# Will this change to a Trainium2 kernel pass its check?

The kernel runs 3 model parts in a row (gpt2xl, stablelm, starcoder3) on the 8 cores of one Trainium2 chip. It is written with Tile and Bass and kept as a source tree under src/, which a build step joins into one file. The check builds it, runs it in the instruction-level simulator with the race detector on, and compares the outputs with a reference. The source before the change passes.

## The change

~~~diff
--- a/src/common/gemm.py
+++ b/src/common/gemm.py
@@ -1,4 +1,4 @@
-def chain(m, s, out, bank, pairs, *ready, before=None):
+def chain(m, s, out, bank, pairs, *ready):
     m.pe.wait(*ready, *bank.freed)
     n = len(pairs)
     for k, (lhsT, rhs) in enumerate(pairs):
@@ -10,4 +10,16 @@
             seen.add(t.tensor.name)
             s.last(m.pe, t)
     return mark
+def twins(m, s, rows, cols, bank, pairs, *ready):
+    parts = [bank.f32[a:a + rows, 0:cols] for a in (0, 64)]
+    m.pe.wait(*ready, *bank.freed)
+    n = len(pairs)
+    for k, (lhsT, rhs) in enumerate(pairs):
+        inst = m.nc.tensor.matmul(parts[k % 2], lhsT, rhs, start=k < 2, stop=k >= n - 2, tile_position=(0, 64 * (k % 2)))
+    mark, seen = m.pe.tick(inst), set()
+    for t in (bank.f32, *(t for pair in pairs for t in pair)):
+        if t.tensor.name not in seen:
+            seen.add(t.tensor.name)
+            s.last(m.pe, t)
+    return parts, mark
 
--- a/src/common/tables.py
+++ b/src/common/tables.py
@@ -10,7 +10,7 @@
     m.pick = p("pick", "K", 4032, [128, 112])
     m.minus_half = p("minus_half", "K", 1792, [128, 1], F32)
     m.zeros = p("zeros", "K", 1600, [128, 64])
-    m.warm = p("warm", "K", 2304, [128, 1], F32)
+    m.warm = p("warm", "K", 1728, [128, 1], F32)
     m.stage2 = p("stage2", "H", 768, [80, 128])
     m.silu_free = [(), ()]
     m.y0all = [m.nc.dram_tensor(f"y0all{n}", [8, rows, 1600], BF16)[:, :, :] for n, rows in enumerate((32, 64))]
--- a/src/gpt2xl/attention.py
+++ b/src/gpt2xl/attention.py
@@ -8,14 +8,18 @@
         odd, even = m.bank[6 + n % 2], m.bank[6 + (n + 1) % 2]
         if n + 1 < len(UNITS):
             half, slot = UNITS[n + 1]
-            maxes[n + 1] = scores.row_max(m, s, slot, half, m.bank[0:3], ())
+            maxes[n + 1] = scores.row_max(m, s, slot, half, m.bank[0:3], 0)
         if 0 <= n < len(UNITS):
             half, slot = UNITS[n]
             row = scores.max_row(m, s, slot, half, odd, (maxes[n],))
         if 0 <= n - 1 < len(UNITS):
             ph, ps = UNITS[n - 1]
             _, read[n - 1] = scores.mixed(m, s, ps, ph, m.PT[(n - 1) % 2], even, m.rinv[n % 2], probs[n - 1])
+        if n + 1 < len(UNITS) and UNITS[n + 1][0]:
+            half, slot = UNITS[n + 1]
+            maxes[n + 1] = scores.row_max(m, s, slot, half, m.bank[0:3], 1)
         if 0 <= n < len(UNITS):
+            half, slot = UNITS[n]
             probs[n] = scores.probabilities(m, s, slot, half, m.PT[n % 2], m.bank[3:6], row, (read.get(n - 2),))
 def run_a(m, state):
     with section(m, "attend_a") as s:
--- a/src/gpt2xl/front.py
+++ b/src/gpt2xl/front.py
@@ -2,7 +2,7 @@
 from src.common.lines import section
 from src.gpt2xl import config as c
 from src.gpt2xl import loads, norm1, pads, qkv, vectors
-ORDER = "S0 S1 C0 S2 T0 V0 C1 S3 T1 C2 S4 T2 V1 V2 C3 S5 T3 Q00 Q01 C4 T4 K00 K01 C5 T5 V3 V4 Q10 V5 Q11 K10 K11".split()
+ORDER = "S0 S1 C0 S2 T0 V0 C1 S3 T1 C2 S4 T2 V1 V2 C3 S5 T3 C4 Q00 T4 C5 Q01 T5 K00 K01 V3 V4 Q10 V5 Q11 K10 K11".split()
 def start(m):
     m.pid = m.nc.sync.partition_id()
     with section(m, "start") as s:
@@ -48,5 +48,5 @@
                 cols = cols or consts.turned(m, s, m.stage1b, m.cols1, 26, 4, bank, stage)
                 ready = [mark for i in range(3) for mark in turned[3 * b + i]]
                 wt, dst, bias = (m.wq, m.QT, 26) if step[0] == "Q" else (m.wk, m.KTr, 28)
-                qkv.heads(m, s, wt, dst, bias, b, int(step[2]), bank, w[step[0]], cols, *ready)
+                qkv.heads(m, s, wt, dst, bias, b, int(step[2]), bank, cols, w[step[0]], *ready)
 
--- a/src/gpt2xl/plan.py
+++ b/src/gpt2xl/plan.py
@@ -35,7 +35,7 @@
     m.stage1c = p("stage1c", "H", 512, [33, 128])
     m.st = [p(f"st{i}", "K", at, [128, 4, 6], F32) for i, at in enumerate((2304, 2112))]
     m.mv = [p(f"mv{i}", "K", at, [128, 4], F32) for i, at in enumerate((2400, 2208))]
-    m.mx = p("mx", "K", 1760, [128, 3, 2], F32)
+    m.mx = [p(f"mx{i}", "K", at, [128, 3, 2], F32) for i, at in enumerate((1760, 1824))]
     m.negm = p("negm", "K", 2432, [128, c.SLOTS, c.BLOCKS])
     m.rinv = [p(f"rinv{i}", "K", at, [128, 3], F32) for i, at in enumerate((2496, 2240))]
     m.bv = p("bv", "K", 2528, [128, 256])
--- a/src/gpt2xl/qkv.py
+++ b/src/gpt2xl/qkv.py
@@ -2,7 +2,7 @@
 from src.gpt2xl import config as c
 ACT = mybir.ActivationFunctionType
 ALU = mybir.AluOpType
-def heads(m, s, w, dst, bias, half, mt, bank, *ready):
+def heads(m, s, w, dst, bias, half, mt, bank, cols, *ready):
     nc = m.nc
     ps = bank.f32[:, 0:c.HALF]
     m.pe.wait(*ready, *bank.freed)
@@ -10,9 +10,9 @@
         inst = nc.tensor.matmul(ps, w[:, k, 128 * mt:128 * mt + 128], m.hT[half][:, k, :], start=k == 0, stop=k == c.KT - 1)
     mark = m.pe.tick(inst)
     col, t = m.cols1[:, bias + mt:bias + mt + 1], dst[half]
-    m.act.wait(mark, *ready)
+    m.act.wait(mark, cols)
     a = m.act.tick(nc.scalar.activation(t[0:64, 2 * mt, :], ps[0:64, :], ACT.Identity, bias=col[0:64, :]))
-    m.dve.wait(mark, *ready)
+    m.dve.wait(mark, cols)
     d = m.dve.tick(nc.vector.tensor_scalar(t[0:64, 2 * mt + 1, :], ps[64:128, :], col[64:128, :], None, ALU.add))
     bank.freed = (a, d)
     s.last(m.pe, w, bank.f32, m.hT[half])
--- a/src/gpt2xl/scores.py
+++ b/src/gpt2xl/scores.py
@@ -10,26 +10,25 @@
             out.append((i, 0, c.HALF, 0))
         out.append((i, half, 128 * (i + 1), half))
     return out
-def row_max(m, s, slot, half, banks, ready):
-    nc, used = m.nc, 0
-    for i, kh, n, col in pieces(half):
+def row_max(m, s, slot, half, banks, part):
+    nc, todo, mark, mx = m.nc, pieces(half), None, m.mx[slot % 2]
+    for used, (i, kh, n, col) in list(enumerate(todo))[3 * part:3 * part + 3]:
         bank = banks[used % len(banks)]
-        used += 1
-        m.pe.wait(*ready, *bank.freed)
+        m.pe.wait(*bank.freed)
         last = kh == half
         inst = nc.tensor.matmul(bank.f32[:, 0:n], m.QT[half][:, slot, 128 * i:128 * i + 128], m.KTr[kh][:, slot, 0:n], start=True, stop=not last)
         if last:
             inst = nc.tensor.matmul(bank.f32[:, n - 128:n], m.ident, m.mask_qk, start=False, stop=True)
         m.dve.wait(m.pe.tick(inst))
-        out = m.mx[:, i, col:col + 1] if half else m.negm[:, slot, i:i + 1]
+        out = mx[:, i, col:col + 1] if half else m.negm[:, slot, i:i + 1]
         mark = m.dve.tick(nc.vector.tensor_reduce(out, bank.f32[:, 0:n], AX.X, ALU.max, negate=not half))
         bank.freed = (mark,)
         s.last(m.pe, bank.f32, m.QT[half], m.KTr[kh], m.ident, m.mask_qk)
-        s.last(m.dve, bank.f32, m.negm, m.mx)
-    if half:
+        s.last(m.dve, bank.f32, mx if half else m.negm)
+    if half and part:
         m.dve.wait(mark)
-        mark = m.dve.tick(nc.vector.tensor_reduce(m.negm[:, slot, 3:6], m.mx, AX.X, ALU.max, negate=True))
-        s.last(m.dve, m.negm, m.mx)
+        mark = m.dve.tick(nc.vector.tensor_reduce(m.negm[:, slot, 3:6], mx, AX.X, ALU.max, negate=True))
+        s.last(m.dve, m.negm, mx)
     return mark
 def max_row(m, s, slot, half, bank, ready):
     nc = m.nc
--- a/src/schedule.py
+++ b/src/schedule.py
@@ -1,3 +1,4 @@
+from concourse import mybir
 from src.common import consts, exchange, warm
 from src.common.lines import section
 from src.common.stream import tiled
@@ -91,8 +92,9 @@
     with section(m, "hidden_b") as s:
         names = ((m.w3[:, :, 0:384], "w_q"), (m.w3[:, :, 384:416], "w_k"), (m.w3[:, :, 416:448], "w_v"))
         weights(m, s, [(t, "starcoder3_" + name) for t, name in names])
-        m.stream.load(s, m.b3, [(m.b3[:, a:a + n], m.ins["starcoder3_" + name][None, :]) for a, name, n in ((0, "b_q", 384), (384, "b_k", 32), (416, "b_v", 32))])
-        m.stream.load(s, m.bo3, [(m.bo3, m.ins["starcoder3_b_o"][None, :])])
+        wide = lambda name: m.ins["starcoder3_" + name][None, :].partition_broadcast(24)
+        m.stream.load(s, m.b3w, [(m.b3w[:, a:a + n], wide(name)) for a, name, n in ((0, "b_q", 384), (384, "b_k", 32), (416, "b_v", 32))])
+        m.stream.load(s, m.bo3w, [(m.bo3w, wide("b_o"))])
         for f in range(3, c2.FT):
             hidden2.run(m, s, f, m.bank[4 + 2 * (f % 2):6 + 2 * (f % 2)])
         down2.pad(m, s)
@@ -105,6 +107,8 @@
         enter3.gather_parts(m, x, n)
     down2.scatter(m, x, 0)
     with section(m, "rows3") as s:
+        m.act.tick(m.nc.scalar.activation(m.warm, m.minus_half, mybir.ActivationFunctionType.Exp))
+        s.last(m.act, m.warm, m.minus_half)
         for n in range(2):
             down2.chunk(m, s, 1, n, m.bank[4 + n])
         mark = enter3.rows(m, s, m.bank[0:4])
@@ -117,34 +121,32 @@
 def starcoder3(m, x):
     ready = stablelm_down(m, x)
     with section(m, "project3") as s:
-        warm.keep(m, s, m.bank[7], 4)
         h3 = enter3.turn(m, s, ready, m.bank[0])
-        warm.keep(m, s, m.bank[7], 7)
+        warm.keep(m, s, m.bank[7], 6)
         project3.run(m, s, h3, m.bank[1])
+        output3.residual(m, s)
+        warm.keep(m, s, m.bank[7], 16)
     project3.scatter(m, x)
     down2.scatter(m, x, 1)
-    with section(m, "finish2") as s:
-        warm.keep(m, s, m.bank[7], 8)
-        down2.finish(m, s, m.bank[2:6])
-        warm.keep(m, s, m.bank[7], 12)
-    down2.send(m, x)
     with section(m, "attend3") as s:
         ready = rotary3.run(m, s, m.bank[0])
         past, new = m.bank[1:3], m.bank[3]
         views, marks = scores3.raw(m, s, ready, past, new)
-        m.sp.wait(marks[1])
         warm.keep(m, s, m.bank[7], 3)
         mark = scores3.minus_max(m, s, views, marks, new, past, m.bank[0])
         warm.keep(m, s, m.bank[7], 2)
         marks = scores3.exponentials(m, s, views, mark, new, past)
-        warm.keep(m, s, m.bank[7], 6)
+        warm.keep(m, s, m.bank[7], 3)
         values3.run(m, s, marks, m.bank[4], m.bank[5])
-        warm.keep(m, s, m.bank[7], 18)
-    down2.store(m)
     values3.gather(m, x)
+    with section(m, "finish2") as s:
+        down2.finish(m, s, m.bank[0:4])
+        warm.keep(m, s, m.bank[7], 7)
+    down2.send(m, x)
     with section(m, "output3") as s:
         output3.run(m, s, m.bank[6])
     output3.send(m, x)
+    down2.store(m)
 def phase(m, sems, outs, *stages):
     with exchange.opened(m, outs, sems) as cc:
         x = exchange.Phase(m, cc)
--- a/src/starcoder3/enter.py
+++ b/src/starcoder3/enter.py
@@ -30,6 +30,7 @@
 def centre(m, s, mark):
     mark = norm.scales(m, s, m.mv3, c.EPS, norm.aggregate(m, s, m.st3, m.mv3, 4, mark, again=2))
     ready = [norm.centred(m, s, line, m.xhat3[:, a:b], m.x3[:, a:b], m.mv3, mark) for line, a, b in ((m.dve, 0, 1280), (m.act, 1280, 2048))]
+    m.pool.wait(*ready)
     whole = m.pool.tick(m.nc.gpsimd.tensor_copy(m.x3[:, 2048:3072], m.x3[:, 0:1024]))
     s.last(m.pool, m.x3)
     m.stream.load(s, m.x3own, [(m.x3own, m.x3[:, bass.ds(m.pid * 384, 384)])], whole, reads=(m.x3,))
--- a/src/starcoder3/output.py
+++ b/src/starcoder3/output.py
@@ -8,12 +8,15 @@
         src = m.mixall.rearrange("p c (g t x) -> p g x c t", g=2, t=3)[:, g]
         marks.append(m.dve.tick(v.tensor_copy(m.mixc[:, 12 * g:12 * g + 12, :].rearrange("p x (c t) -> p x c t", c=8), src)))
     s.last(m.dve, m.mixall, m.mixc)
-    ps = bank.f32[0:24, 0:384]
-    pairs = [(m.mixc[:, h, :], m.wo3[:, h, :]) for h in range(24)] + [(m.ones[0:1, 0:24], m.bo3)]
-    m.dve.wait(gemm.chain(m, s, ps, bank, pairs, *marks))
-    mark = m.dve.tick(v.tensor_tensor(m.y3, ps, m.x3own, ALU.add))
+    (low, high), mark = gemm.twins(m, s, 24, 384, bank, [(m.mixc[:, h, :], m.wo3[:, h, :]) for h in range(24)], *marks)
+    m.dve.wait(mark)
+    m.dve.wait(m.dve.tick(v.tensor_tensor(m.y3f, low, m.x3b, ALU.add)))
+    mark = m.dve.tick(v.tensor_tensor(m.y3, high, m.y3f, ALU.add))
     bank.freed = (mark,)
-    s.last(m.dve, m.y3, m.x3own, bank.f32)
+    s.last(m.dve, m.y3, m.y3f, m.x3b, bank.f32)
+def residual(m, s):
+    m.pool.tick(m.nc.gpsimd.tensor_tensor(m.x3b, m.x3own, m.bo3w, ALU.add))
+    s.last(m.pool, m.x3b, m.x3own, m.bo3w)
 def send(m, x):
     x.gather(m.y2all, m.y3, "R t n -> S t (R n)")
     m.nc.sync.dma_start(m.outs[2], m.y2all)
--- a/src/starcoder3/plan.py
+++ b/src/starcoder3/plan.py
@@ -14,6 +14,8 @@
     m.xhat3 = p("xhat3", "D", 14336, [24, 2048])
     m.y3 = p("y3", "D", 0, [24, 384])
     m.x3own = p("x3own", "D", 1024, [24, 384])
+    m.x3b = p("x3b", "H", 0, [24, 384], F32)
+    m.y3f = p("y3f", "H", 1536, [24, 384], F32)
     m.mixc = p("mixc", "D", 18432, [128, 24, 24])
     m.h3T = p("h3T", "G", 8192, [128, c.KT, 24])
     m.q3 = p("q3", "B", 0, [24, 448], F32)
@@ -31,13 +33,13 @@
     m.snb = p("snb", "B", 7328, [3, 72])
     m.diag = p("diag", "B", 7488, [72, 72])
     m.neg72 = p("neg72", "B", 7648, [72, 1], F32)
-    m.bo3 = p("bo3", "B", 7680, [1, 384])
+    m.bo3w = p("bo3w", "B", 7680, [24, 384])
     m.P3 = p("P3", "G", 0, [128, c.NJ, c.NS])
     m.pnew = p("pnew", "G", 1600, [3, 72])
     m.mixT3 = p("mixT3", "G", 1792, [128, 72])
     m.rs = p("rs", "G", 1984, [128, 72], F32)
     m.mixall = p("mixall", "G", 2304, [128, 8, 72])
-    m.b3 = p("b3", "F", 17792, [1, 448])
+    m.b3w = p("b3w", "F", 17792, [24, 448])
     m.gained3 = p("gained3", "D", 4096, [128, c.KT, 24], F32)
     m.mv3 = p("mv3", "K", 2272, [24, 4], F32)
     m.cosb = p("cosb", "K", 3040, [72, 64])
--- a/src/starcoder3/project.py
+++ b/src/starcoder3/project.py
@@ -1,10 +1,14 @@
-from src.common import flip, gemm
+from concourse import mybir
+from src.common import gemm
 from src.starcoder3 import config as c
+ALU = mybir.AluOpType
 def run(m, s, ready, bank):
-    ps = bank.f32[0:24, 0:448]
-    pairs = [(m.h3T[:, k, :], m.w3[:, k, :]) for k in range(c.KT)] + [(m.ones[0:1, 0:24], m.b3)]
-    mark = gemm.chain(m, s, ps, bank, pairs, ready)
-    flip.copied(m, s, m.dve, m.q3, ps, mark, bank)
+    (low, high), mark = gemm.twins(m, s, 24, 448, bank, [(m.h3T[:, k, :], m.w3[:, k, :]) for k in range(c.KT)], ready)
+    m.dve.wait(mark)
+    m.dve.wait(m.dve.tick(m.nc.vector.tensor_tensor(m.q3, low, m.b3w, ALU.add)))
+    mark = m.dve.tick(m.nc.vector.tensor_tensor(m.q3, high, m.q3, ALU.add))
+    bank.freed = (mark,)
+    s.last(m.dve, m.q3, m.b3w, bank.f32)
 def scatter(m, x):
     x.scatter(m.q72, m.q3[:, 0:384].rearrange("t (h e) -> t h e", h=3), "R (S t) h e -> S (R t h) e")
     x.scatter(m.kn, m.q3[:, 384:416], "R (S t) n -> S t (R n)")
~~~

## Review

The diff splits m.mx into two tiles at K offsets 1760 and 1824 and moves m.warm to K 1728, so bytes in region K may now be shared. Starting from those names: which tiles are placed in K, at which offsets and with which shapes, across the whole of src/?

~~~text
$ grep -rnE '"K", (at|[0-9]+)' src
src/starcoder3/plan.py:42:    m.mv3 = p("mv3", "K", 2272, [24, 4], F32)
src/starcoder3/plan.py:43:    m.cosb = p("cosb", "K", 3040, [72, 64])
src/starcoder3/plan.py:44:    m.sinb = p("sinb", "K", 3168, [72, 64])
src/starcoder3/plan.py:45:    m.ss = p("ss", "K", 3296, [72, 2, 64], F32)
src/starcoder3/plan.py:46:    m.st3 = p("st3", "K", 1952, [24, 6, 6], F32)
src/starcoder3/plan.py:47:    m.pick8 = p("pick8", "K", 3808, [64, 24])
src/starcoder3/plan.py:48:    m.mask3 = p("mask3", "K", 3872, [3, 2, 3, 12])
src/common/tables.py:4:    m.ident = p("ident", "K", 0, [128, 128])
src/common/tables.py:5:    m.mask_qk = p("mask_qk", "K", 256, [128, 128])
src/common/tables.py:6:    m.mask_kq = p("mask_kq", "K", 512, [128, 128])
src/common/tables.py:7:    m.ones = p("ones", "K", 768, [128, 128])
src/common/tables.py:8:    m.cols1 = p("cols1", "K", 1024, [128, 64], F32)
src/common/tables.py:9:    m.cols2 = p("cols2", "K", 1280, [128, 80], F32)
src/common/tables.py:10:    m.pick = p("pick", "K", 4032, [128, 112])
src/common/tables.py:11:    m.minus_half = p("minus_half", "K", 1792, [128, 1], F32)
src/common/tables.py:12:    m.zeros = p("zeros", "K", 1600, [128, 64])
src/common/tables.py:13:    m.warm = p("warm", "K", 2304, [128, 1], F32)
src/gpt2xl/plan.py:36:    m.st = [p(f"st{i}", "K", at, [128, 4, 6], F32) for i, at in enumerate((2304, 2112))]
src/gpt2xl/plan.py:37:    m.mv = [p(f"mv{i}", "K", at, [128, 4], F32) for i, at in enumerate((2400, 2208))]
src/gpt2xl/plan.py:38:    m.mx = p("mx", "K", 1760, [128, 3, 2], F32)
src/gpt2xl/plan.py:39:    m.negm = p("negm", "K", 2432, [128, c.SLOTS, c.BLOCKS])
src/gpt2xl/plan.py:40:    m.rinv = [p(f"rinv{i}", "K", at, [128, 3], F32) for i, at in enumerate((2496, 2240))]
src/gpt2xl/plan.py:41:    m.bv = p("bv", "K", 2528, [128, 256])
src/stablelm/plan.py:17:    m.st2 = p("st2", "K", 1824, [96, 5, 6], F32)
src/stablelm/plan.py:18:    m.mv2 = p("mv2", "K", 2272, [96, 4], F32)
~~~

Region K holds zeros at 1600 (64 two-byte columns, to 1728), warm at 1728, mx0 at 1760 to 1784, minus_half at 1792, and mx1 at 1824 to 1848, where st2 of src/stablelm/plan.py:17 also starts. Following section, which src/schedule.py imports from src/common/lines.py: how are s.last and a wait recorded, and what does it guard?

~~~text
$ cat -n src/common/lines.py | sed -n '1,70p'
1	from contextlib import contextmanager
2	class Line:
3	    def __init__(self, m, name, engine, step=1):
4	        self.name, self.e, self.sem, self.step = name, engine, m.tc.alloc_semaphore("line_" + name), step
5	        self.n, self.seen, self.part = 0, {}, None
6	    def tick(self, inst):
7	        inst.then_inc(self.sem, self.step)
8	        self.n += self.step
9	        return self, self.n, self.part
10	    def wait(self, *marks):
11	        for mark in marks:
12	            if mark is None or mark[2] != self.part or self.seen.get(mark[0].name, 0) >= mark[1]:
13	                continue
14	            self.seen[mark[0].name] = mark[1]
15	            self.e.wait_ge(mark[0].sem, mark[1])
16	    def mark(self):
17	        return self, self.n, self.part
18	    def settle(self):
19	        self.wait(self.mark())
20	class Section:
21	    def __init__(self, m, serial):
22	        self.m, self.ends, self.serial = m, {}, serial
23	    def last(self, line, *tensors):
24	        for t in tensors:
25	            name = t.tensor.name
26	            self.ends.setdefault(name, [self.m.arena.whole[name], {}])[1][line.name] = (line, line.n)
27	    def fill(self, done):
28	        for t, by in self.ends.values():
29	            for line, n in by.values():
30	                done.setdefault((line.sem, n), []).append(t)
31	        for line in self.m.lines:
32	            if line.n:
33	                done.setdefault((line.sem, line.n), [])
34	@contextmanager
35	def section(m, name):
36	    done, s = {}, Section(m, m.sections)
37	    m.sections += 1
38	    for line in m.lines:
39	        line.n, line.seen, line.part = 0, {}, s.serial
40	    with m.tc.tile_critical(name=name, done=done):
41	        yield s
42	        s.fill(done)
43	def make(m):
44	    nc = m.nc
45	    m.sections = 0
46	    m.pe, m.act, m.dve, m.pool, m.sp = (
47	        Line(m, n, e) for n, e in (("pe", nc.tensor), ("act", nc.scalar), ("dve", nc.vector), ("pool", nc.gpsimd), ("sp", nc.sync)))
48	    m.lines = [m.pe, m.act, m.dve, m.pool, m.sp]
~~~

Lines 6 to 19 show that a mark names a line, a count and a section; wait skips it when seen already or from another section. Lines 23 to 30 record each tensor's last count. Open hazard: row_max is split into two parts that fill one mx tile before negm is written. In the file of row_max, which marks guard negm, mx and the banks, and who consumes them?

~~~text
$ cat -n src/gpt2xl/scores.py | sed -n '1,80p'
1	from concourse import mybir
2	from src.gpt2xl import config as c
3	ACT = mybir.ActivationFunctionType
4	ALU = mybir.AluOpType
5	AX = mybir.AxisListType
6	def pieces(half):
7	    out = []
8	    for i in range(3):
9	        if half:
10	            out.append((i, 0, c.HALF, 0))
11	        out.append((i, half, 128 * (i + 1), half))
12	    return out
13	def row_max(m, s, slot, half, banks, ready):
14	    nc, used = m.nc, 0
15	    for i, kh, n, col in pieces(half):
16	        bank = banks[used % len(banks)]
17	        used += 1
18	        m.pe.wait(*ready, *bank.freed)
19	        last = kh == half
20	        inst = nc.tensor.matmul(bank.f32[:, 0:n], m.QT[half][:, slot, 128 * i:128 * i + 128], m.KTr[kh][:, slot, 0:n], start=True, stop=not last)
21	        if last:
22	            inst = nc.tensor.matmul(bank.f32[:, n - 128:n], m.ident, m.mask_qk, start=False, stop=True)
23	        m.dve.wait(m.pe.tick(inst))
24	        out = m.mx[:, i, col:col + 1] if half else m.negm[:, slot, i:i + 1]
25	        mark = m.dve.tick(nc.vector.tensor_reduce(out, bank.f32[:, 0:n], AX.X, ALU.max, negate=not half))
26	        bank.freed = (mark,)
27	        s.last(m.pe, bank.f32, m.QT[half], m.KTr[kh], m.ident, m.mask_qk)
28	        s.last(m.dve, bank.f32, m.negm, m.mx)
29	    if half:
30	        m.dve.wait(mark)
31	        mark = m.dve.tick(nc.vector.tensor_reduce(m.negm[:, slot, 3:6], m.mx, AX.X, ALU.max, negate=True))
32	        s.last(m.dve, m.negm, m.mx)
33	    return mark
34	def max_row(m, s, slot, half, bank, ready):
35	    nc = m.nc
36	    ps = bank.bf16[0:1, 512:896]
37	    m.pe.wait(*ready, *bank.freed)
38	    for i in range(3):
39	        col = 3 * half + i
40	        inst = nc.tensor.transpose(ps[:, 128 * i:128 * i + 128], m.negm[:, slot, col:col + 1], m.ident)
41	    m.act.wait(m.pe.tick(inst))
42	    mark = m.act.tick(nc.scalar.copy(m.QT[half][64:65, slot, :], ps))
43	    bank.freed = (mark,)
44	    s.last(m.pe, bank.f32, m.negm, m.ident)
45	    s.last(m.act, bank.f32, m.QT[half])
46	    return mark
47	def probabilities(m, s, slot, half, PT, banks, row, free):
48	    nc, used = m.nc, 0
49	    m.act.wait(*free)
50	    for j in range(3 * half + 3):
51	        bank = banks[used % len(banks)]
52	        used += 1
53	        d = j - 3 * half
54	        lo = max(0, d) * 128
55	        m.pe.wait(row, *bank.freed)
56	        inst = nc.tensor.matmul(bank.f32[:, lo:c.HALF], m.KTr[j // 3][:, slot, 128 * (j % 3):128 * (j % 3) + 128],
57	                                m.QT[half][:, slot, lo:c.HALF], start=True, stop=d < 0)
58	        if d >= 0:
59	            inst = nc.tensor.matmul(bank.f32[:, lo:lo + 128], m.ident, m.mask_kq, start=False, stop=True)
60	        m.act.wait(m.pe.tick(inst))
61	        mark = m.act.tick(nc.scalar.activation(PT[:, j, lo:c.HALF], bank.f32[:, lo:c.HALF], ACT.Exp, scale=0.125))
62	        bank.freed = (mark,)
63	        s.last(m.pe, bank.f32, m.KTr[j // 3], m.QT[half], m.ident, m.mask_kq)
64	        s.last(m.act, bank.f32, PT)
65	    return mark
66	def mixed(m, s, slot, half, PT, bank, rinv, ready):
67	    nc = m.nc
68	    ps = bank.f32[:, 0:195].rearrange("p (i e) -> p i e", i=3)
69	    m.pe.wait(ready, *bank.freed)
70	    for i in range(3):
71	        b = 3 * half + i
72	        for j in range(b + 1):
73	            inst = nc.tensor.matmul(ps[:, i, :], PT[:, j, 128 * i:128 * i + 128], m.V[:, j, slot, :], start=j == 0, stop=j == b)
74	    pe = m.pe.tick(inst)
75	    m.dve.wait(pe)
76	    m.dve.wait(m.dve.tick(nc.vector.reciprocal(rinv, ps[:, :, 64])))
77	    mark = m.dve.tick(nc.vector.tensor_tensor(m.mix[half][:, :, 64 * slot:64 * slot + 64], ps[:, :, 0:64],
78	                                              rinv.unsqueeze(2).to_broadcast([128, 3, 64]), ALU.mult))
79	    bank.freed = (mark,)
80	    s.last(m.pe, PT, m.V, bank.f32)
~~~

Lines 13 to 46 show row_max guards its banks by bank.freed. From the hunk for attention.py: in which order do units run, and where do banks 0 to 7 lie?

~~~text
$ cat -n src/gpt2xl/attention.py | sed -n '1,60p'
1	from src.common.lines import section
2	from src.gpt2xl import config as c
3	from src.gpt2xl import scores
4	UNITS = [(h, s) for h in range(2) for s in range(c.SLOTS)]
5	def steps(m, s, first, last, state):
6	    maxes, probs, read = state
7	    for n in range(first, last):
8	        odd, even = m.bank[6 + n % 2], m.bank[6 + (n + 1) % 2]
9	        if n + 1 < len(UNITS):
10	            half, slot = UNITS[n + 1]
11	            maxes[n + 1] = scores.row_max(m, s, slot, half, m.bank[0:3], ())
12	        if 0 <= n < len(UNITS):
13	            half, slot = UNITS[n]
14	            row = scores.max_row(m, s, slot, half, odd, (maxes[n],))
15	        if 0 <= n - 1 < len(UNITS):
16	            ph, ps = UNITS[n - 1]
17	            _, read[n - 1] = scores.mixed(m, s, ps, ph, m.PT[(n - 1) % 2], even, m.rinv[n % 2], probs[n - 1])
18	        if 0 <= n < len(UNITS):
19	            probs[n] = scores.probabilities(m, s, slot, half, m.PT[n % 2], m.bank[3:6], row, (read.get(n - 2),))
20	def run_a(m, state):
21	    with section(m, "attend_a") as s:
22	        steps(m, s, -1, 5, state)
23	def run_b(m, state):
24	    with section(m, "attend_b") as s:
25	        steps(m, s, 5, len(UNITS) + 1, state)
~~~

The scores.py hunk picks mx by slot parity, and lines 4 to 25 put max_row of unit n in the PE order before part 0 of unit n+2; the other users of the banks are not shown. From the front.py hunk: how do ORDER, cols and ready fit the changed arguments of qkv.heads?

~~~text
$ cat -n src/gpt2xl/front.py | sed -n '1,56p'
1	from src.common import consts, warm
2	from src.common.lines import section
3	from src.gpt2xl import config as c
4	from src.gpt2xl import loads, norm1, pads, qkv, vectors
5	ORDER = "S0 S1 C0 S2 T0 V0 C1 S3 T1 C2 S4 T2 V1 V2 C3 S5 T3 Q00 Q01 C4 T4 K00 K01 C5 T5 V3 V4 Q10 V5 Q11 K10 K11".split()
6	def start(m):
7	    m.pid = m.nc.sync.partition_id()
8	    with section(m, "start") as s:
9	        for b in range(3):
10	            loads.x(m, s, b, by=m.act)
11	def run(m):
12	    with section(m, "front") as s:
13	        x = [None] * 3
14	        w = {"V": loads.heads(m, s, m.wv, "w_v")}
15	        x.append(loads.x(m, s, 3))
16	        bv = vectors.of_values(m, s)
17	        w["Q"] = loads.heads(m, s, m.wq, "w_q")
18	        x.append(loads.x(m, s, 4))
19	        x.append(loads.x(m, s, 5))
20	        stage = vectors.of_heads(m, s)
21	        w["K"] = loads.heads(m, s, m.wk, "w_k")
22	        loads.up(m, s)
23	        vectors.rest(m, s)
24	        g_a = None
25	        scaled, centred, turned, xhat_free, used, cols = {}, {}, {}, {}, 0, None
26	        for step in ORDER:
27	            b = int(step[1])
28	            if step[0] == "S":
29	                scaled[b] = norm1.statistics(m, s, b, x[b], centred.get(b - 2))
30	                if b == 5:
31	                    pads.attention(m, s)
32	            elif step[0] == "C":
33	                g_a = g_a or consts.turned(m, s, m.stage1, m.cols1, 0, 26, m.bank[4])
34	                centred[b] = norm1.centre(m, s, b, scaled[b], xhat_free.get(b - 3))
35	                if b == 5:
36	                    loads.big(m, s, centred[5])
37	            elif step[0] == "T":
38	                if b == 0:
39	                    warm.keep(m, s, m.bank[7], 8, scaled[0])
40	                turned[b], xhat_free[b] = norm1.turn(m, s, b, centred[b], g_a)
41	                if b < 3:
42	                    warm.keep(m, s, m.bank[7], 8)
43	            else:
44	                bank, used = m.bank[4 + used % 4], used + 1
45	                if step[0] == "V":
46	                    qkv.values(m, s, b, bank, bv, w["V"], *turned[b])
47	                    continue
48	                cols = cols or consts.turned(m, s, m.stage1b, m.cols1, 26, 4, bank, stage)
49	                ready = [mark for i in range(3) for mark in turned[3 * b + i]]
50	                wt, dst, bias = (m.wq, m.QT, 26) if step[0] == "Q" else (m.wk, m.KTr, 28)
51	                qkv.heads(m, s, wt, dst, bias, b, int(step[2]), bank, w[step[0]], cols, *ready)
~~~

Front: cols and w marks stay single arguments, and C4 now stands before Q00, C5 between Q00 and Q01. Open hazards: H, B, F, K bytes newly shared, warm and minus_half alive late, finish2 after attend3 on banks 0 to 3, DVE operands at differing partitions. Where across src/ are those regions and tiles placed, used and released?

~~~text
$ grep -rnE '"[HDGBF]", |m\.warm|minus_half|\.whole|b3w?\b|m\.x3own|free\(|release|arena\(' src
src/starcoder3/output.py:14:    mark = m.dve.tick(v.tensor_tensor(m.y3, ps, m.x3own, ALU.add))
src/starcoder3/output.py:16:    s.last(m.dve, m.y3, m.x3own, bank.f32)
src/starcoder3/project.py:5:    pairs = [(m.h3T[:, k, :], m.w3[:, k, :]) for k in range(c.KT)] + [(m.ones[0:1, 0:24], m.b3)]
src/starcoder3/plan.py:8:    m.y0odd = p("y0odd", "B", 16896, [64, 1600])
src/starcoder3/plan.py:9:    m.w3 = p("w3", "B", 20800, [128, c.KT, 448])
src/starcoder3/plan.py:11:    m.p16 = [p(f"p16{n}", "D", 1024 * n, [128, 512]) for n in range(4)]
src/starcoder3/plan.py:12:    m.p8 = [p(f"p8{n}", "D", 4096 + 1024 * n, [64, 512]) for n in range(4)]
src/starcoder3/plan.py:13:    m.x3 = p("x3", "D", 8192, [24, c.D])
src/starcoder3/plan.py:14:    m.xhat3 = p("xhat3", "D", 14336, [24, 2048])
src/starcoder3/plan.py:15:    m.y3 = p("y3", "D", 0, [24, 384])
src/starcoder3/plan.py:16:    m.x3own = p("x3own", "D", 1024, [24, 384])
src/starcoder3/plan.py:17:    m.mixc = p("mixc", "D", 18432, [128, 24, 24])
src/starcoder3/plan.py:18:    m.h3T = p("h3T", "G", 8192, [128, c.KT, 24])
src/starcoder3/plan.py:19:    m.q3 = p("q3", "B", 0, [24, 448], F32)
src/starcoder3/plan.py:20:    m.q72 = p("q72", "B", 1792, [72, 128], F32)
src/starcoder3/plan.py:21:    m.kn = p("kn", "B", 2304, [3, 256], F32)
src/starcoder3/plan.py:22:    m.vn = p("vn", "B", 3328, [3, 256], F32)
src/starcoder3/plan.py:23:    m.vnb = p("vnb", "B", 4352, [3, 256])
src/starcoder3/plan.py:24:    m.turn = [p(f"turn{i}", "B", 4864 + 512 * i, [72, 128], F32) for i in range(2)]
src/starcoder3/plan.py:25:    m.turn += [p(f"turn{i}", "D", i * 1024, [3, 256], F32) for i in (2, 3)]
src/starcoder3/plan.py:26:    m.qr = p("qr", "B", 5888, [72, 128])
src/starcoder3/plan.py:27:    m.kr = p("kr", "B", 6144, [3, 256])
src/starcoder3/plan.py:28:    m.qT3 = p("qT3", "B", 6656, [128, 72])
src/starcoder3/plan.py:29:    m.kT3 = p("kT3", "B", 6816, [128, 2, 3])
src/starcoder3/plan.py:30:    m.mx3 = [p(f"mx3{i}", "B", 6848 + 160 * i, [128, 72]) for i in range(3)]
src/starcoder3/plan.py:31:    m.snb = p("snb", "B", 7328, [3, 72])
src/starcoder3/plan.py:32:    m.diag = p("diag", "B", 7488, [72, 72])
src/starcoder3/plan.py:33:    m.neg72 = p("neg72", "B", 7648, [72, 1], F32)
src/starcoder3/plan.py:34:    m.bo3 = p("bo3", "B", 7680, [1, 384])
src/starcoder3/plan.py:35:    m.P3 = p("P3", "G", 0, [128, c.NJ, c.NS])
src/starcoder3/plan.py:36:    m.pnew = p("pnew", "G", 1600, [3, 72])
src/starcoder3/plan.py:37:    m.mixT3 = p("mixT3", "G", 1792, [128, 72])
src/starcoder3/plan.py:38:    m.rs = p("rs", "G", 1984, [128, 72], F32)
src/starcoder3/plan.py:39:    m.mixall = p("mixall", "G", 2304, [128, 8, 72])
src/starcoder3/plan.py:40:    m.b3 = p("b3", "F", 17792, [1, 448])
src/starcoder3/plan.py:41:    m.gained3 = p("gained3", "D", 4096, [128, c.KT, 24], F32)
src/starcoder3/enter.py:35:    m.stream.load(s, m.x3own, [(m.x3own, m.x3[:, bass.ds(m.pid * 384, 384)])], whole, reads=(m.x3,))
src/schedule.py:94:        m.stream.load(s, m.b3, [(m.b3[:, a:a + n], m.ins["starcoder3_" + name][None, :]) for a, name, n in ((0, "b_q", 384), (384, "b_k", 32), (416, "b_v", 32))])
src/common/norm.py:22:    m.pool.wait(m.pool.tick(g.tensor_tensor(mv[:, 2:3], mv[:, 1:2], m.minus_half[lo:lo + n, :], ALU.pow)))
src/common/norm.py:24:    s.last(m.pool, mv, m.minus_half)
(85 lines in all)
~~~

The listing showed 40 of 85 lines: x3own is D 1024, b3 is F 17792, bo3 is B 7680, h3T is G 8192; tenants of H and of F in other plans were cut off. Following the schedule.py hunks and src/schedule.py:94: in which section does centre load x3own, and what do finish2, store and the gathers surround?

~~~text
$ cat -n src/schedule.py | sed -n '72,151p'
72	    def sums(s):
73	        mark = finish.run(m, s, (0, 1), low, c2.STATS, enter2.statistics(m, s))
74	        centred[0] = enter2.centre(m, s, mark)
75	    block(m, x, 3, low, sums)
76	    with section(m, "turn2") as s:
77	        enter2.turn(m, s, centred[0], m.bank[0])
78	    enter2.gather(m, x)
79	    enter3.gather_residual(m, x)
80	    exchanges.send_y0(m, x, 0)
81	    block(m, x, 4, high)
82	    exchanges.store_y0(m, 0)
83	    block(m, x, 5, low)
84	def stablelm_up(m, x):
85	    with section(m, "hidden_a") as s:
86	        for f in range(3):
87	            hidden2.run(m, s, f, m.bank[4 + 2 * (f % 2):6 + 2 * (f % 2)])
88	    with section(m, "finish_b") as s:
89	        finish.run(m, s, (2, 3, 4, 5), m.bank[0:4], c1.CHUNKS)
90	    exchanges.send_y0(m, x, 1)
91	    with section(m, "hidden_b") as s:
92	        names = ((m.w3[:, :, 0:384], "w_q"), (m.w3[:, :, 384:416], "w_k"), (m.w3[:, :, 416:448], "w_v"))
93	        weights(m, s, [(t, "starcoder3_" + name) for t, name in names])
94	        m.stream.load(s, m.b3, [(m.b3[:, a:a + n], m.ins["starcoder3_" + name][None, :]) for a, name, n in ((0, "b_q", 384), (384, "b_k", 32), (416, "b_v", 32))])
95	        m.stream.load(s, m.bo3, [(m.bo3, m.ins["starcoder3_b_o"][None, :])])
96	        for f in range(3, c2.FT):
97	            hidden2.run(m, s, f, m.bank[4 + 2 * (f % 2):6 + 2 * (f % 2)])
98	        down2.pad(m, s)
99	def stablelm_down(m, x):
100	    for n in range(4):
101	        with section(m, f"down2_{n}") as s:
102	            if not n:
103	                weights(m, s, [(m.wo3, "starcoder3_w_o")])
104	            down2.chunk(m, s, 0, n, m.bank[n])
105	        enter3.gather_parts(m, x, n)
106	    down2.scatter(m, x, 0)
107	    with section(m, "rows3") as s:
108	        for n in range(2):
109	            down2.chunk(m, s, 1, n, m.bank[4 + n])
110	        mark = enter3.rows(m, s, m.bank[0:4])
111	        m.sp.wait(mark)
112	        ready = enter3.centre(m, s, mark)
113	        for n in range(2, 4):
114	            down2.chunk(m, s, 1, n, m.bank[4 + n])
115	    exchanges.store_y0(m, 1)
116	    return ready
117	def starcoder3(m, x):
118	    ready = stablelm_down(m, x)
119	    with section(m, "project3") as s:
120	        warm.keep(m, s, m.bank[7], 4)
121	        h3 = enter3.turn(m, s, ready, m.bank[0])
122	        warm.keep(m, s, m.bank[7], 7)
123	        project3.run(m, s, h3, m.bank[1])
124	    project3.scatter(m, x)
125	    down2.scatter(m, x, 1)
126	    with section(m, "finish2") as s:
127	        warm.keep(m, s, m.bank[7], 8)
128	        down2.finish(m, s, m.bank[2:6])
129	        warm.keep(m, s, m.bank[7], 12)
130	    down2.send(m, x)
131	    with section(m, "attend3") as s:
132	        ready = rotary3.run(m, s, m.bank[0])
133	        past, new = m.bank[1:3], m.bank[3]
134	        views, marks = scores3.raw(m, s, ready, past, new)
135	        m.sp.wait(marks[1])
136	        warm.keep(m, s, m.bank[7], 3)
137	        mark = scores3.minus_max(m, s, views, marks, new, past, m.bank[0])
138	        warm.keep(m, s, m.bank[7], 2)
139	        marks = scores3.exponentials(m, s, views, mark, new, past)
140	        warm.keep(m, s, m.bank[7], 6)
141	        values3.run(m, s, marks, m.bank[4], m.bank[5])
142	        warm.keep(m, s, m.bank[7], 18)
143	    down2.store(m)
144	    values3.gather(m, x)
145	    with section(m, "output3") as s:
146	        output3.run(m, s, m.bank[6])
147	    output3.send(m, x)
148	def phase(m, sems, outs, *stages):
149	    with exchange.opened(m, outs, sems) as cc:
150	        x = exchange.Phase(m, cc)
151	        for stage in stages:
~~~

Line 112 calls centre, which loads x3own (enter.py:35), in section rows3, and the diff places residual in the later project3, so that order depends on section edges; marks from rows3 are skipped there. The diff puts x3b at H 0, y3f at H 1536 and b3w at F 17792: which tiles share H and F?

~~~text
$ grep -rnE '"[HF]"|\bwhole\b|add_dep|overlap|b_o2|down2\.(finish|scatter|send|store)|class Arena|def (finish|scatter|send|store|opened|p|place)\b' src
src/starcoder3/output.py:17:def send(m, x):
src/starcoder3/project.py:8:def scatter(m, x):
src/starcoder3/plan.py:3:def place(m):
src/starcoder3/plan.py:40:    m.b3 = p("b3", "F", 17792, [1, 448])
src/starcoder3/enter.py:33:    whole = m.pool.tick(m.nc.gpsimd.tensor_copy(m.x3[:, 2048:3072], m.x3[:, 0:1024]))
src/starcoder3/enter.py:35:    m.stream.load(s, m.x3own, [(m.x3own, m.x3[:, bass.ds(m.pid * 384, 384)])], whole, reads=(m.x3,))
src/schedule.py:106:    down2.scatter(m, x, 0)
src/schedule.py:125:    down2.scatter(m, x, 1)
src/schedule.py:128:        down2.finish(m, s, m.bank[2:6])
src/schedule.py:130:    down2.send(m, x)
src/schedule.py:143:    down2.store(m)
src/common/arena.py:21:class Arena:
src/common/arena.py:27:        self.whole = {b.f32.tensor.name: b.f32 for b in self.bank}
src/common/arena.py:28:    def place(self, name, zone, at, shape, dtype=BF16):
src/common/arena.py:35:        self.whole[t.tensor.name] = t
src/common/lines.py:26:            self.ends.setdefault(name, [self.m.arena.whole[name], {}])[1][line.name] = (line, line.n)
src/common/tables.py:2:def place(m):
src/common/tables.py:14:    m.stage2 = p("stage2", "H", 768, [80, 128])
src/common/exchange.py:14:    def scatter(self, out, src, pattern, **sizes):
src/common/exchange.py:31:def opened(m, outs, sems):
src/build.py:181:    def place(name):
src/gpt2xl/config.py:10:def place(b):
src/gpt2xl/plan.py:3:def place(m):
src/gpt2xl/plan.py:10:    m.xhat = [p(f"centred{i}", "F", 3072 + 3200 * i, [128, c.D]) for i in range(3)]
src/gpt2xl/plan.py:11:    m.PT = [p(f"PT{i}", "F", 7680 + 4608 * i, [128, 6, c.HALF]) for i in range(2)]
src/gpt2xl/plan.py:12:    m.mix = [p(f"mix{h}", "F", 16896 + 1536 * h, [128, 3, 256]) for h in range(2)]
src/gpt2xl/plan.py:13:    m.mixown = p("mixown", "F", 0, [96, 8, 192])
src/gpt2xl/plan.py:14:    m.mix24 = p("mix24", "F", 3072, [96, 8, 64])
src/gpt2xl/plan.py:15:    m.mixT = p("mixT", "F", 4096, [128, c.KT, 96])
src/gpt2xl/plan.py:16:    m.xhat2 = p("xhat2", "F", 7680, [96, c.D])
src/gpt2xl/plan.py:17:    m.h2own = p("h2own", "F", 10880, [128, 2, c.KT, 48])
src/gpt2xl/plan.py:18:    m.part = [p(f"part{b}", "F", 3200 * b, [128, c.D]) for b in range(c.BLOCKS)]
src/gpt2xl/plan.py:24:    m.xres = p("xres", "H", 0, [96, c.D], F32)
src/gpt2xl/plan.py:29:    m.wup6 = p("wup6", "F", 13408, [128, c.KT, 128])
src/gpt2xl/plan.py:33:    m.stage1 = p("stage1", "H", 0, [26, 128])
src/gpt2xl/plan.py:34:    m.stage1b = p("stage1b", "H", 256, [4, 128])
src/gpt2xl/plan.py:35:    m.stage1c = p("stage1c", "H", 512, [33, 128])
src/stablelm/down.py:17:def scatter(m, x, j):
src/stablelm/down.py:21:def finish(m, s, banks):
src/stablelm/down.py:33:def send(m, x):
(45 lines in all)
~~~

H holds xres at 0 over 96 partitions, stage1 at 0, stage1c at 512 and stage2 at 768; F holds many tenants, among them part and xhat2, so bytes are reused in time. Following place in src/common/arena.py:28: how are tiles at the same bytes kept apart, and is a tile ever given back?

~~~text
$ cat -n src/common/arena.py | sed -n '1,50p'
1	from concourse import mybir
2	BF16, F32 = mybir.dt.bfloat16, mybir.dt.float32
3	P = 128
4	SLAB = 212_800
5	ZONE = dict(
6	    A=0,
7	    B=41_600,
8	    C=84_800,
9	    D=129_856,
10	    E=149_824,
11	    F=166_720,
12	    G=186_688,
13	    H=202_112,
14	    K=208_512,
15	)
16	class Bank:
17	    def __init__(self, nc, n):
18	        self.f32 = nc.alloc_psum_tensor(f"bank{n}", [P, 512], F32)[:]
19	        self.bf16 = self.f32.bitcast(BF16)
20	        self.freed = ()
21	class Arena:
22	    def __init__(self, nc):
23	        self.nc = nc
24	        self.base = (nc.sbuf_base + 31) // 32 * 32
25	        self.slab = nc.alloc_sbuf_tensor("slab", [P, SLAB], mybir.dt.uint8)
26	        self.bank = [Bank(nc, n) for n in range(8)]
27	        self.whole = {b.f32.tensor.name: b.f32 for b in self.bank}
28	    def place(self, name, zone, at, shape, dtype=BF16):
29	        size = 4 if dtype == F32 else 2
30	        for n in shape[1:]:
31	            size *= n
32	        start = ZONE[zone] + at
33	        assert start % 32 == 0 and start + size <= SLAB, (name, start, size)
34	        t = self.nc.alloc_sbuf_tensor_at(name, list(shape), dtype, offset=self.base + start)[:]
35	        self.whole[t.tensor.name] = t
36	        return t
~~~

Lines 28 to 36 place tiles at fixed bytes with alignment checked and no giving back in them, so contents may be overwritten by a later section. The diff moves finish2 after residual's write at H 0 to 1536 and after attend3. Following finish at src/stablelm/down.py:21: which tiles does it read, and what do send and store use?

~~~text
$ cat -n src/stablelm/down.py | sed -n '1,50p'
1	from concourse import mybir
2	from src.common import flip, gemm
3	from src.common.consts import rows_of
4	from src.stablelm import config as c
5	ALU = mybir.AluOpType
6	OWN = slice(64, 96)
7	def chunk(m, s, j, n, bank):
8	    a, rows = 512 * n, 64 if j else 128
9	    ps = bank.f32[0:rows, :]
10	    pairs = [(m.hid2[0:c.frows(f), f, 128 * j:128 * j + rows], m.wd2[0:c.frows(f), f, a:a + 512]) for f in range(c.FT)]
11	    out = m.part2[4][0:rows, a:a + 512] if j else m.part2[n]
12	    flip.copied(m, s, (m.dve, m.act)[n % 2], out, ps, gemm.chain(m, s, ps, bank, pairs), bank)
13	def pad(m, s):
14	    m.pool.settle()
15	    m.pool.tick(m.nc.gpsimd.memset(m.part2[4][64:128, :], 0.0))
16	    s.last(m.pool, m.part2[4])
17	def scatter(m, x, j):
18	    for n in range(4) if not j else (4,):
19	        out = m.recv2[0][:, 512 * n:512 * n + 512] if not j else m.recv2[1]
20	        x.scatter(out, m.part2[n], "R (S a) n -> S (R a) n")
21	def finish(m, s, banks):
22	    y = m.y0[OWN, :]
23	    for bank, (a, size) in zip(banks, c.CHUNKS):
24	        ps = bank.f32[OWN, 0:size]
25	        pairs = [(rows_of(m, 16 * j, 32), m.recv2[j][:, a:a + size]) for j in range(2)]
26	        m.dve.wait(gemm.chain(m, s, ps, bank, pairs))
27	        cut = min(size, c.DIN - a)
28	        mark = m.dve.tick(m.nc.vector.tensor_tensor(m.y1[OWN, a:a + cut], ps[:, 0:cut], y[:, a:a + cut], ALU.add))
29	        if cut < size:
30	            mark = m.dve.tick(m.nc.vector.tensor_tensor(m.y1[OWN, a + cut:a + size], ps[:, cut:size], y[:, 0:size - cut], ALU.add))
31	        bank.freed = (mark,)
32	        s.last(m.dve, bank.f32, m.y1, m.y0)
33	def send(m, x):
34	    x.gather(m.y1all, m.y1[OWN, :], "R (j a) n -> S (j R a) n", j=2)
35	def store(m):
36	    m.nc.sync.dma_start(m.outs[1], m.y1all[0:192, :], cond=m.pid == 0, max_dma_last_dim=2048)
~~~

Lines 21 to 32 show finish reads y0 and recv2 and writes y1 at partitions 64 to 96, and line 36 shows store reads y1all; those lines name no H tile and no bytes. The delayed finish2 is safe only where attend3 and x3b leave them: where do y0, y1, recv2, part2, wo3 and the cache tiles lie, and who else lies in E or H?

~~~text
$ grep -rnE 'm\.(y0|y1|recv2|part2|wo3|hid2|wd2|y1all|[a-z]*past[a-z0-9]*|[kvKV][cCpP][a-zA-Z0-9]*|[KV]T?3) \+?= |^ZONE|"[EH]", (at|[0-9])|(recv2|part2|[kKvV]T?3|cache|past)[^ ]*", "[A-K]"' src
src/starcoder3/plan.py:5:    m.KT3 = p("KT3", "A", 24576, [128, c.PAIRS, c.NJ, 128])
src/starcoder3/plan.py:6:    m.Kn = p("Kn", "E", 0, [128, c.PAIRS, c.NJ, 128])
src/starcoder3/plan.py:7:    m.V3 = p("V3", "E", 0, [128, c.PAIRS, c.NJ, 128])
src/starcoder3/plan.py:10:    m.wo3 = p("wo3", "C", 0, [128, c.KT, 384])
src/starcoder3/plan.py:29:    m.kT3 = p("kT3", "B", 6816, [128, 2, 3])
src/starcoder3/plan.py:42:    m.mv3 = p("mv3", "K", 2272, [24, 4], F32)
src/starcoder3/plan.py:48:    m.mask3 = p("mask3", "K", 3872, [3, 2, 3, 12])
src/common/arena.py:5:ZONE = dict(
src/common/tables.py:14:    m.stage2 = p("stage2", "H", 768, [80, 128])
src/common/tables.py:17:    m.y1all = m.nc.dram_tensor("y1all", [256, 2048], BF16)[:, :]
src/gpt2xl/plan.py:8:    m.wq, m.wk, m.wv = (p(f"w{n}", "E", 6656 * i, [128, c.KT, 256]) for i, n in enumerate("qkv"))
src/gpt2xl/plan.py:23:    m.y0 = p("y0own", "G", 10752, [96, c.D])
src/gpt2xl/plan.py:24:    m.xres = p("xres", "H", 0, [96, c.D], F32)
src/gpt2xl/plan.py:33:    m.stage1 = p("stage1", "H", 0, [26, 128])
src/gpt2xl/plan.py:34:    m.stage1b = p("stage1b", "H", 256, [4, 128])
src/gpt2xl/plan.py:35:    m.stage1c = p("stage1c", "H", 512, [33, 128])
src/stablelm/plan.py:7:    m.wd2 = p("wd2", "A", 0, [128, c.FT, c.D])
src/stablelm/plan.py:12:    m.part2 = [p(f"part2{n}", "B", 8448 + 1024 * n, [128, 512]) for n in range(4)] + [p("part24", "B", 12544, [128, c.D])]
src/stablelm/plan.py:13:    m.hid2 = p("hid2", "G", 0, [128, c.FT, c.T])
src/stablelm/plan.py:15:    m.recv2 = [p(f"recv2{j}", "F", 9600 + 4096 * j, [128, c.D]) for j in range(2)]
src/stablelm/plan.py:16:    m.y1 = p("y1own", "G", 4096, [96, c.D])
~~~

recv2 runs from F 9600 to at most 17792 if D is 2048, where b3w starts; y1 is G 4096, y0 G 10752, so the shown attend3 tiles miss them. Part2 starts at B 8448 where bo3w ends. Open: the callers of twins add operands at partitions 64 and 0, and partition_broadcast on a two-dimensional view; which library lines rule on these?

~~~text
$ grep -rnE 'def partition_broadcast|same (start |base )?partition|(start|base)_partition.*(==|!=)|assert.*tile_position|both.*(SBUF|PSUM)|def tile_critical' lib/concourse
(library or docs, not printed)
~~~

The grep pointed to lib/concourse/ap.pyi:79, which declares partition_broadcast, and to bass.py:1112, a message in a custom operation against two PSUM inputs; it printed no rule on tensor_tensor operands at partitions 64 and 0, so that stays open. The split of row_max is covered on the read lines. Does the changed kernel pass the check?

## Verdict

1. The change splits row_max around mixed, doubles mx, moves finish2 behind attend3, adds twins and residual, reorders front.
2. mx: scores.py:29-31 waits on the last reduction's DVE count, which covers the earlier part, since lines.py:15 waits for at least that count. mixed (74-78) adds DVE ticks between, in order. Before unit n+2 reuses mx, max_row of unit n has made PE wait on maxes[n] (37), or the section edge intervenes. The second part precedes the next max_row.
3. Bytes in K: mx0 1760 to 1784, minus_half 1792, mx1 1824 to 1848, warm 1728 after zeros. st2 at 1824 belongs to stablelm; its separation by section is likely.
4. finish reads recv2 (F 9600 to likely 17792), where b3w starts, and y0 (G 10752), and writes y1 (G 4096). The placements read show no attend3 tile there. bo3w ends at B 8448, where part2 starts. xres shares H with x3b; its last use was not read.
5. heads: PE still waits on ready, and both readers of ps and cols1 wait on the PE mark and cols.
6. x3own is loaded in rows3 and read in project3; section edges likely order it. Exchange order was not read.
7. The weightiest open risk is refusal of twins' DVE operands at partitions 64 and 0, or of partition_broadcast; no line read forbids either. Passing is likelier.

Forecast: passes.

## The check

~~~text
tile_stack_gpt2xl_stablelm_starcoder3.py: 43 modules, 1458 lines
Relative error of output 0 in the simulator: 3.959e-03
Relative error of output 1 in the simulator: 5.571e-03
Relative error of output 2 in the simulator: 6.178e-03
1 passed
~~~

## What the pass rests on

The check passed, so the partition and broadcast doubts are answered, though the output does not say why. The split rests on the DVE self-wait before the final reduction over mx in row_max. Does the documentation say that two instructions of one engine need a semaphore between a write and its read, and does the race detector check it?

~~~text
$ grep -rnE 'same.engine|own (writes|results)|race detector|RaceCondition' docs
(library or docs, not printed)
~~~

Following the scores.py hunk in the changed source: where does the wait before the final reduction over mx stand, and what precedes it on DVE?

~~~text
$ cat -n src/gpt2xl/scores.py | sed -n '13,82p'
13	def row_max(m, s, slot, half, banks, part):
14	    nc, todo, mark, mx = m.nc, pieces(half), None, m.mx[slot % 2]
15	    for used, (i, kh, n, col) in list(enumerate(todo))[3 * part:3 * part + 3]:
16	        bank = banks[used % len(banks)]
17	        m.pe.wait(*bank.freed)
18	        last = kh == half
19	        inst = nc.tensor.matmul(bank.f32[:, 0:n], m.QT[half][:, slot, 128 * i:128 * i + 128], m.KTr[kh][:, slot, 0:n], start=True, stop=not last)
20	        if last:
21	            inst = nc.tensor.matmul(bank.f32[:, n - 128:n], m.ident, m.mask_qk, start=False, stop=True)
22	        m.dve.wait(m.pe.tick(inst))
23	        out = mx[:, i, col:col + 1] if half else m.negm[:, slot, i:i + 1]
24	        mark = m.dve.tick(nc.vector.tensor_reduce(out, bank.f32[:, 0:n], AX.X, ALU.max, negate=not half))
25	        bank.freed = (mark,)
26	        s.last(m.pe, bank.f32, m.QT[half], m.KTr[kh], m.ident, m.mask_qk)
27	        s.last(m.dve, bank.f32, mx if half else m.negm)
28	    if half and part:
29	        m.dve.wait(mark)
30	        mark = m.dve.tick(nc.vector.tensor_reduce(m.negm[:, slot, 3:6], mx, AX.X, ALU.max, negate=True))
31	        s.last(m.dve, m.negm, mx)
32	    return mark
33	def max_row(m, s, slot, half, bank, ready):
34	    nc = m.nc
35	    ps = bank.bf16[0:1, 512:896]
36	    m.pe.wait(*ready, *bank.freed)
37	    for i in range(3):
38	        col = 3 * half + i
39	        inst = nc.tensor.transpose(ps[:, 128 * i:128 * i + 128], m.negm[:, slot, col:col + 1], m.ident)
40	    m.act.wait(m.pe.tick(inst))
41	    mark = m.act.tick(nc.scalar.copy(m.QT[half][64:65, slot, :], ps))
42	    bank.freed = (mark,)
43	    s.last(m.pe, bank.f32, m.negm, m.ident)
44	    s.last(m.act, bank.f32, m.QT[half])
45	    return mark
46	def probabilities(m, s, slot, half, PT, banks, row, free):
47	    nc, used = m.nc, 0
48	    m.act.wait(*free)
49	    for j in range(3 * half + 3):
50	        bank = banks[used % len(banks)]
51	        used += 1
52	        d = j - 3 * half
53	        lo = max(0, d) * 128
54	        m.pe.wait(row, *bank.freed)
55	        inst = nc.tensor.matmul(bank.f32[:, lo:c.HALF], m.KTr[j // 3][:, slot, 128 * (j % 3):128 * (j % 3) + 128],
56	                                m.QT[half][:, slot, lo:c.HALF], start=True, stop=d < 0)
57	        if d >= 0:
58	            inst = nc.tensor.matmul(bank.f32[:, lo:lo + 128], m.ident, m.mask_kq, start=False, stop=True)
59	        m.act.wait(m.pe.tick(inst))
60	        mark = m.act.tick(nc.scalar.activation(PT[:, j, lo:c.HALF], bank.f32[:, lo:c.HALF], ACT.Exp, scale=0.125))
61	        bank.freed = (mark,)
62	        s.last(m.pe, bank.f32, m.KTr[j // 3], m.QT[half], m.ident, m.mask_kq)
63	        s.last(m.act, bank.f32, PT)
64	    return mark
65	def mixed(m, s, slot, half, PT, bank, rinv, ready):
66	    nc = m.nc
67	    ps = bank.f32[:, 0:195].rearrange("p (i e) -> p i e", i=3)
68	    m.pe.wait(ready, *bank.freed)
69	    for i in range(3):
70	        b = 3 * half + i
71	        for j in range(b + 1):
72	            inst = nc.tensor.matmul(ps[:, i, :], PT[:, j, 128 * i:128 * i + 128], m.V[:, j, slot, :], start=j == 0, stop=j == b)
73	    pe = m.pe.tick(inst)
74	    m.dve.wait(pe)
75	    m.dve.wait(m.dve.tick(nc.vector.reciprocal(rinv, ps[:, :, 64])))
76	    mark = m.dve.tick(nc.vector.tensor_tensor(m.mix[half][:, :, 64 * slot:64 * slot + 64], ps[:, :, 0:64],
77	                                              rinv.unsqueeze(2).to_broadcast([128, 3, 64]), ALU.mult))
78	    bank.freed = (mark,)
79	    s.last(m.pe, PT, m.V, bank.f32)
80	    s.last(m.dve, bank.f32, rinv, m.mix[half])
81	    return mark, pe
~~~

In the scores.py lines the wait is line 29, stands once, and directly before it comes the last column reduction (line 24). The docs grep pointed to 02-vector-engine.md lines 325 to 354, on write then read inside DVE and on instructions that are held. Which instructions are held, and is this pair one?

~~~text
$ cat -n docs/trainium-docs/engines/02-vector-engine.md | sed -n '322,358p'
(library or docs, not printed)
~~~

Both mx and rinv start at partition 0, as do the outputs, so the final reduction is likely not held. Does taking away line 29's self-wait in row_max make the detector report the pair on mx?

The DVE self-wait at src/gpt2xl/scores.py:29 makes the final reduction of a second-half unit (line 30) read mx only after the column reductions of line 24 from both parts have finished writing it; its mark is the last of them. Without the wait, line 30 reads mx with no wait on the last column reduction, so the race detector should report a RaceCondition on mx0 or mx1 in section attend_a or attend_b.

~~~diff
--- a/src/gpt2xl/scores.py
+++ b/src/gpt2xl/scores.py
@@ -26,7 +26,6 @@
         s.last(m.pe, bank.f32, m.QT[half], m.KTr[kh], m.ident, m.mask_qk)
         s.last(m.dve, bank.f32, mx if half else m.negm)
     if half and part:
-        m.dve.wait(mark)
         mark = m.dve.tick(nc.vector.tensor_reduce(m.negm[:, slot, 3:6], mx, AX.X, ALU.max, negate=True))
         s.last(m.dve, m.negm, mx)
     return mark
~~~

Data race: the detector should report a RaceCondition between the column reduction at src/gpt2xl/scores.py line 24 and the final reduction over mx, both on DVE, likely in mx0 first, since unit 4 uses slot 0.

~~~text
tile_stack_gpt2xl_stablelm_starcoder3.py: 43 modules, 1457 lines
E   concourse.bass_interp.WorkerRaceCondition: Worker process crashed during simulation: 1 (exit code 1), 2 (exit code 1), 3 (exit code 1), 4 (exit code 1), 5 (exit code 1), 6 (exit code 1), 7 (exit code 1), 8 (exit code 1)
E   Worker 1 raised bass_rust.RaceCondition: Single-core race (core 0)
E   READ(timed_kernel/mx0_166) without proper synchronization with prior op WRITE(timed_kernel/mx0_166) which is DVE instruction #112, but this READ is only synchronized with DVE instructions through #110.
E   Prior Instruction I-1196 : DVE TensorReduce wait:S[line_pe]>=66 out=[dt.float32@timed_kernel/mx0_166_set+3:[[6, 128], [1, 1]]] in=[dt.float32@bank0_set:[[512, 128], [1, 256]]] op=AluOpType.max axis=AxisListType.X negate=False  update:S[line_dve]++1 layer=timed_kernel
E   Current Instruction I-1206 : DVE TensorReduce out=[dt.bfloat16@timed_kernel/negm_168_set+3:[[24, 128], [1, 3]]] in=[dt.float32@timed_kernel/mx0_166_set:[[6, 128], [2, 3], [1, 2]]] op=AluOpType.max axis=AxisListType.X negate=True  update:S[line_dve]++1 layer=timed_kernel
E   Prior WRITE AP: PhysicalAccessPattern(ap=[[6, 128], [1, 1]], offset=3, dtype=dt.float32, dynamic_ap_info=None, memref='timed_kernel/mx0_166', memsetref='timed_kernel/mx0_166_set', shape_register=None, bass_ap=None)
E   Current READ AP: PhysicalAccessPattern(ap=[[6, 128], [2, 3], [1, 2]], offset=0, dtype=dt.float32, dynamic_ap_info=None, memref='timed_kernel/mx0_166', memsetref='timed_kernel/mx0_166_set', shape_register=None, bass_ap=None)
E   Shadow view of prior WRITE:592
E   Shadow view of current READ:598
E   Prior Instruction Traceback:
E     File "test_sim_stack_gpt2xl_stablelm_starcoder3.py", line 1161, in test_tile_stack_gpt2xl_stablelm_starcoder3
E       _rtest()
E     File "test_sim_stack_gpt2xl_stablelm_starcoder3.py", line 867, in test_tile_stack_gpt2xl_stablelm_starcoder3
E       _ret = tile_stack_gpt2xl_stablelm_starcoder3_kernel(tc, ins, outs)
E     File "src/main.py:30, in tile_stack_gpt2xl_stablelm_starcoder3_kernel
E       schedule__run(m)
E     File "src/schedule.py:159, in schedule__run
E       schedule__phase(m, 8, [m.mixown, m.mix24, *m.h2T], schedule__gpt2xl_middle)
E     File "src/schedule.py:154, in schedule__phase
E       stage(m, x)
E     File "src/schedule.py:44, in schedule__gpt2xl_middle
E       gpt2xl_attention__run_a(m, state)
E     File "src/gpt2xl/attention.py:26, in gpt2xl_attention__run_a
E       gpt2xl_attention__steps(m, s, -1, 5, state)
E     File "src/gpt2xl/attention.py:20, in gpt2xl_attention__steps
E       maxes[n + 1] = gpt2xl_scores__row_max(m, s, slot, half, m.bank[0:3], 1)
E     File "src/gpt2xl/scores.py:24, in gpt2xl_scores__row_max
E       mark = m.dve.tick(nc.vector.tensor_reduce(out, bank.f32[:, 0:n], gpt2xl_scores__AX.X, gpt2xl_scores__ALU.max, negate=not half))
E   Current Instruction Traceback:
E     File "test_sim_stack_gpt2xl_stablelm_starcoder3.py", line 1161, in test_tile_stack_gpt2xl_stablelm_starcoder3
E       _rtest()
E     File "test_sim_stack_gpt2xl_stablelm_starcoder3.py", line 867, in test_tile_stack_gpt2xl_stablelm_starcoder3
E       _ret = tile_stack_gpt2xl_stablelm_starcoder3_kernel(tc, ins, outs)
E     File "src/main.py:30, in tile_stack_gpt2xl_stablelm_starcoder3_kernel
E       schedule__run(m)
E     File "src/schedule.py:159, in schedule__run
E       schedule__phase(m, 8, [m.mixown, m.mix24, *m.h2T], schedule__gpt2xl_middle)
E     File "src/schedule.py:154, in schedule__phase
E       stage(m, x)
E     File "src/schedule.py:44, in schedule__gpt2xl_middle
...
E     File "src/gpt2xl/scores.py:29, in gpt2xl_scores__row_max
E       mark = m.dve.tick(nc.vector.tensor_reduce(m.negm[:, slot, 3:6], mx, gpt2xl_scores__AX.X, gpt2xl_scores__ALU.max, negate=True))
E   caused by RuntimeError: in instruction I-1206: OpDebugInfo(OpDebugInfoData { op_name: None, tensorizer_id: None, filename: Some("tile_stack_gpt2xl_stablelm_starcoder3.py"), lineno: Some(240), bass_funcname: Some("gpt2xl_scores__row_max"), kernel_name: Some("test_tile_stack_gpt2xl_stablelm_starcoder3:timed_kernel"), 
E   (The other workers' errors are in this exception's `raised`, and on stderr.)
1 failed
~~~

## Why

In src/gpt2xl/scores.py, row_max of a second-half unit fills mx in two parts around mixed. In part 1, line 29 makes DVE wait on the mark of the last column reduction before line 30 reduces mx into negm. The changed kernel passed with this wait. With line 29 removed, the run ended in a RaceCondition on mx0, which bears out this wait: the final reduction's read, printed there as line 29, was synchronized with DVE instructions through #110, while the prior write, a part-1 column reduction, was #112. No run isolates the two mx tiles, the moved finish2, twins, residual or the new ORDER.

To carry away: in row_max, the final reduction over mx held with a DVE wait on the last column reduction, and failed when that wait was removed, though write and read were both on DVE.

Read before the verdict: src/common/lines.py:1-70, src/gpt2xl/scores.py:1-80, src/gpt2xl/attention.py:1-60, src/gpt2xl/front.py:1-56, src/schedule.py:72-151, src/common/arena.py:1-50, src/stablelm/down.py:1-50.
